# Will this change to a Trainium2 kernel pass its check?

The kernel runs 3 model parts in a row (vitl, musicgen, llama1b) on the 8 cores of one Trainium2 chip. It is written with Tile and Bass and kept as a source tree under src/, which a build step joins into one file. The check builds it, runs it in the instruction-level simulator with the race detector on, and compares the outputs with a reference. The source before the change passes.

## The change

~~~diff
--- a/src/common/attend.py
+++ b/src/common/attend.py
@@ -1,7 +1,8 @@
+from src.common import qkv
 from src.common.shapes import ACT, ALU, AX, NT, T, by_token, narrow, natural
 KEYED = ((6, 0, 1), (2, 3, 4))
 SCALE = 0.125
-def run(k, n, causal):
+def run(k, n, causal, inputs):
     nc, sb, s = k.nc, k.sb, k.s
     q2, kT, p, v, top, topT = (sb[c] for c in ("q2", "kT", "p", "v", "top", "topT"))
     lo = lambda b: 128 * b if causal else 0
@@ -27,16 +28,17 @@
     def weigh(h):
         H = slice(64 * h, 64 * h + 64)
         for b in range(NT):
-            nc.tensor.wait_ge(s.act, n.act + 2 + 3 * h + b)
+            nc.tensor.wait_ge(s.act, n.act + 3 + 3 * h + b)
             nc.tensor.matmul(k.ps[H, 5, lo(b) : T], lhsT=v[:, b, H], rhs=p[:, h, b, lo(b) :], start=b == 0, stop=b == NT - 1)
             t = nc.tensor.matmul(k.ps[H, 6, lo(b) : T], lhsT=sb["ones"][:], rhs=p[:, h, b, lo(b) :], start=b == 0, stop=b == NT - 1)
         return t
-    nc.tensor.wait_ge(s.act, n.act - 1)
+    nc.tensor.wait_ge(s.act, n.act)
     nc.tensor.wait_ge(s.dve, n.dve)
     for h in range(2):
         for i in range(NT):
             scores(h, i)
-    nc.tensor.wait_ge(s.act, n.act)
+    qkv.values(k, inputs, n.pe + 6)
+    nc.tensor.wait_ge(s.act, n.act + 1)
     for i in range(NT):
         t = nc.tensor.transpose(narrow(k, 7)[:, 128 * i : 128 * i + 128], sb["vT"][:, 128 * i : 128 * i + 128], sb["ident"][:])
     t.then_inc(s.pe, 1)
@@ -45,7 +47,7 @@
             nc.tensor.wait_ge(s.dve, n.dve + b)
         keyed(0, b)
     nc.tensor.wait_ge(s.dve, n.dve + 3)
-    nc.tensor.wait_ge(s.act, n.act + 1)
+    nc.tensor.wait_ge(s.act, n.act + 2)
     turn_top(0)
     keyed(1, 0)
     nc.tensor.wait_ge(s.dve, n.dve + 5)
@@ -66,7 +68,7 @@
         nc.vector.wait_ge(s.pe, n.pe + 3 * h + i + 1)
         nc.vector.reduce_max(top[:, h, i : i + 1], k.ps[:, 3 * h + i, :w], axis=AX.X).then_inc(s.dve, 1)
     def topT_out(h):
-        nc.vector.wait_ge(s.pe, n.pe + 8 + 4 * h)
+        nc.vector.wait_ge(s.pe, n.pe + 9 + 4 * h)
         nc.vector.tensor_copy(topT[:, h, :], narrow(k, 7)[0:3, 512 + 128 * h : 640 + 128 * h]).then_inc(s.dve, 1)
     for i in range(NT):
         maxima(0, i)
@@ -76,17 +78,17 @@
     maxima(1, 2)
     topT_out(1)
     nc.vector.wait_ge(s.gp, n.gp)
-    nc.vector.wait_ge(s.act, n.act + 9)
+    nc.vector.wait_ge(s.act, n.act + 10)
     nc.vector.tensor_tensor(by_token(sb["mixT"][:]), natural(k.ps[:, 5, :T]), natural(sb["rec"][:]), ALU.mult).then_inc(s.dve, 1)
-    nc.scalar.wait_ge(s.pe, n.pe + 7)
+    nc.scalar.wait_ge(s.pe, n.pe + 8)
     nc.scalar.copy(v[:], narrow(k, 7)[:, 0:T].rearrange("p (i e) -> p i e", i=NT)).then_inc(s.act, 1)
     for h in range(2):
         for b in range(NT):
-            nc.scalar.wait_ge(s.pe, n.pe + 9 + 4 * h + b)
+            nc.scalar.wait_ge(s.pe, n.pe + 10 + 4 * h + b)
             nc.scalar.activation(p[:, h, b, lo(b) :], k.ps[:, KEYED[h][b], lo(b) : T], ACT.Exp, scale=SCALE).then_inc(s.act, 1)
-    nc.scalar.wait_ge(s.pe, n.pe + 16)
+    nc.scalar.wait_ge(s.pe, n.pe + 17)
     nc.scalar.activation(sb["rec"][:], k.ps[:, 6, :T], ACT.Ln).then_inc(s.act, 1)
-    nc.scalar.wait_ge(s.act, n.act + 8)
+    nc.scalar.wait_ge(s.act, n.act + 9)
     nc.scalar.activation(sb["rec"][:], sb["rec"][:], ACT.Exp, scale=-1.0).then_inc(s.act, 1)
-    return n._replace(pe=n.pe + 16, act=n.act + 9, dve=n.dve + 9)
+    return n._replace(pe=n.pe + 17, act=n.act + 10, dve=n.dve + 9)
 
--- a/src/common/qkv.py
+++ b/src/common/qkv.py
@@ -1,32 +1,49 @@
+from typing import Any, NamedTuple
 from src.common.sems import RING
 from src.common.shapes import ACT, ALU, KT, T, natural
-def run(k, n, w, first, rhs, order, when, banks, bias=None):
+Q, K, V = 4, 5, 6
+class Inputs(NamedTuple):
+    w: Any
+    first: int
+    rhs: Any
+    order: Any
+    when: dict
+    bias: Any = None
+def products(k, x, j, bank, part):
+    nc, s = k.nc, k.s
+    for a in range(KT)[part]:
+        kk = x.order[a]
+        if j == 0:
+            for sem, value in x.when.get(kk, ()):
+                nc.tensor.wait_ge(sem, value)
+        src, acc = x.rhs(kk), k.ps[:, bank, :T]
+        acc = natural(acc) if len(src.shape) > 2 else acc
+        t = nc.tensor.matmul(acc, lhsT=k.sb[x.w[j]][:, kk, :], rhs=src, start=a == 0, stop=a == KT - 1)
+    return t
+def leave(k, x, engine, dst, src, j, rows):
+    nc = k.nc
+    if x.bias is None:
+        return nc.scalar.copy(dst, src) if engine == "act" else nc.vector.tensor_copy(dst, src)
+    b = x.bias[rows, j : j + 1]
+    if engine == "act":
+        return nc.scalar.activation(dst, src, ACT.Identity, bias=b)
+    return nc.vector.tensor_scalar(dst, src, b, None, ALU.add)
+def run(k, n, x):
     nc, sb, s = k.nc, k.sb, k.s
-    for j, name in enumerate(w):
-        nc.tensor.wait_ge(s.load[(first + j) % RING], 16 * ((first + j) // RING + 1))
-        for a, kk in enumerate(order):
-            if j == 0:
-                for sem, value in when.get(kk, ()):
-                    nc.tensor.wait_ge(sem, value)
-            src, acc = rhs(kk), k.ps[:, banks[j], :T]
-            if len(src.shape) > 2:
-                acc = natural(acc)
-            t = nc.tensor.matmul(acc, lhsT=sb[name][:, kk, :], rhs=src, start=a == 0, stop=a == KT - 1)
-        t.then_inc(s.pe, 1)
-    def leave(engine, dst, src, j, rows):
-        if bias is None:
-            return nc.scalar.copy(dst, src) if engine == "act" else nc.vector.tensor_copy(dst, src)
-        b = bias[rows, j : j + 1]
-        if engine == "act":
-            return nc.scalar.activation(dst, src, ACT.Identity, bias=b)
-        return nc.vector.tensor_scalar(dst, src, b, None, ALU.add)
+    for j, bank, part in ((0, Q, slice(0, 8)), (1, K, slice(0, 8)), (2, V, slice(0, 4))):
+        nc.tensor.wait_ge(s.load[(x.first + j) % RING], 16 * ((x.first + j) // RING + 1))
+        t = products(k, x, j, bank, part)
+        if j < 2:
+            t.then_inc(s.pe, 1)
     nc.scalar.wait_ge(s.pe, n.pe + 1)
     for h in range(2):
         H = slice(64 * h, 64 * h + 64)
-        leave("act", sb["q2"][H, h, :], k.ps[H, banks[0], :T], 0, H).then_inc(s.act, 1)
+        leave(k, x, "act", sb["q2"][H, h, :], k.ps[H, Q, :T], 0, H).then_inc(s.act, 1)
     nc.vector.wait_ge(s.pe, n.pe + 2)
-    leave("dve", sb["kT"][:], k.ps[:, banks[1], :T], 1, slice(0, 128)).then_inc(s.dve, 1)
-    nc.scalar.wait_ge(s.pe, n.pe + 3)
-    leave("act", sb["vT"][:], k.ps[:, banks[2], :T], 2, slice(0, 128)).then_inc(s.act, 1)
-    return n._replace(pe=n.pe + 3, act=n.act + 3, dve=n.dve + 1)
+    leave(k, x, "dve", sb["kT"][:], k.ps[:, K, :T], 1, slice(0, 128)).then_inc(s.dve, 1)
+    return n._replace(pe=n.pe + 2, act=n.act + 2, dve=n.dve + 1)
+def values(k, x, pe):
+    products(k, x, 2, V, slice(4, 8)).then_inc(k.s.pe, 1)
+    k.nc.scalar.wait_ge(k.s.pe, pe + 1)
+    leave(k, x, "act", k.sb["vT"][:], k.ps[:, V, :T], 2, slice(0, 128)).then_inc(k.s.act, 1)
 
--- a/src/musicgen/attention.py
+++ b/src/musicgen/attention.py
@@ -6,8 +6,9 @@
 def run(k, n):
     s, sb = k.s, k.sb
     warm.idle(k, 12)
-    n = qkv.run(k, n, ("m_wq", "m_wk", "m_wv"), cfg.WQ, lambda kk: tile(k, cfg.GATHER_IN, kk), PIECE_TILES[0] + PIECE_TILES[1], arrivals(k, cfg.GATHER_IN), (4, 5, 6))
-    n = attend.run(k, n, causal=True)
+    x = qkv.Inputs(("m_wq", "m_wk", "m_wv"), cfg.WQ, lambda kk: tile(k, cfg.GATHER_IN, kk), PIECE_TILES[0] + PIECE_TILES[1], arrivals(k, cfg.GATHER_IN))
+    n = qkv.run(k, n, x)
+    n = attend.run(k, n, True, x)
     k.nc.gpsimd.wait_ge(s.dve, n.dve)
     exchange.scatter(k, sb["mixall1"][:, :384].rearrange("p (r l) -> p r l", r=8), sb["mixT"][:], s.mix[1], M_MIX, "R p S t -> S p R t")
     return n
--- a/src/vitl/attention.py
+++ b/src/vitl/attention.py
@@ -6,9 +6,10 @@
 def run(k, n):
     s, sb = k.s, k.sb
     when = {kk: [(s.act, n.act - 3 + count(kk, 0)) if e == 0 else (s.dve, n.dve - 5 + count(kk, 1))] for kk, e in enumerate(LEAVE)}
-    n = qkv.run(k, n, ("v_wq", "v_wk", "v_wv"), cfg.WQ, lambda kk: sb["hT"][:, kk, :], range(KT), when, (4, 5, 6), bias=sb["vcol"][:, 16:19])
+    x = qkv.Inputs(("v_wq", "v_wk", "v_wv"), cfg.WQ, lambda kk: sb["hT"][:, kk, :], range(KT), when, sb["vcol"][:, 16:19])
+    n = qkv.run(k, n, x)
     n = consts.build_picks(k, n)
-    n = attend.run(k, n, causal=False)
+    n = attend.run(k, n, False, x)
     k.nc.gpsimd.wait_ge(s.dve, n.dve)
     k.nc.gpsimd.wait_ge(s.entered, 16)
     exchange.scatter(k, sb["mixall0"][:, :384].rearrange("p (r l) -> p r l", r=8), sb["mixT"][:], s.mix[0], V_MIX, "R p S t -> S p R t")
~~~

## Review

The diff moves the second half of the V product into attend.run, between the scores and the transposes, and shifts the semaphore counts there. What is the full order of matmuls, banks and waits in src/common/attend.py before the change?

~~~text
$ cat -n src/common/attend.py | sed -n '1,80p'
1	from src.common.shapes import ACT, ALU, AX, NT, T, by_token, narrow, natural
2	KEYED = ((6, 0, 1), (2, 3, 4))
3	SCALE = 0.125
4	def run(k, n, causal):
5	    nc, sb, s = k.nc, k.sb, k.s
6	    q2, kT, p, v, top, topT = (sb[c] for c in ("q2", "kT", "p", "v", "top", "topT"))
7	    lo = lambda b: 128 * b if causal else 0
8	    def scores(h, i):
9	        w = 128 * (i + 1) if causal else T
10	        bank = k.ps[:, 3 * h + i, :]
11	        t = nc.tensor.matmul(bank[:, :w], lhsT=q2[:, h, 128 * i : 128 * i + 128], rhs=kT[:, :w], start=True, stop=not causal)
12	        if causal:
13	            t = nc.tensor.matmul(bank[:, 128 * i : w], lhsT=sb["ident"][:], rhs=sb["mask_qk"][:], start=False, stop=True)
14	        t.then_inc(s.pe, 1)
15	    def keyed(h, b):
16	        bank = k.ps[:, KEYED[h][b], :]
17	        nc.tensor.matmul(bank[:, lo(b) : T], lhsT=kT[:, 128 * b : 128 * b + 128], rhs=q2[:, h, lo(b) :], start=True, stop=False)
18	        if causal:
19	            nc.tensor.matmul(bank[:, lo(b) : lo(b) + 128], lhsT=sb["ident"][:], rhs=sb["mask_kq"][:], start=False, stop=False)
20	    def fold(h, b):
21	        bank = k.ps[:, KEYED[h][b], :]
22	        for i in range(lo(b) // 128, NT):
23	            t = nc.tensor.matmul(bank[:, 128 * i : 128 * i + 128], lhsT=sb["minus3"][:, i, :], rhs=topT[:, h, :], start=False, stop=i == NT - 1)
24	        t.then_inc(s.pe, 1)
25	    def turn_top(h):
26	        nc.tensor.transpose(narrow(k, 7)[0:3, 512 + 128 * h : 640 + 128 * h], top[:, h, 0:3], sb["ident"][:]).then_inc(s.pe, 1)
27	    def weigh(h):
28	        H = slice(64 * h, 64 * h + 64)
29	        for b in range(NT):
30	            nc.tensor.wait_ge(s.act, n.act + 2 + 3 * h + b)
31	            nc.tensor.matmul(k.ps[H, 5, lo(b) : T], lhsT=v[:, b, H], rhs=p[:, h, b, lo(b) :], start=b == 0, stop=b == NT - 1)
32	            t = nc.tensor.matmul(k.ps[H, 6, lo(b) : T], lhsT=sb["ones"][:], rhs=p[:, h, b, lo(b) :], start=b == 0, stop=b == NT - 1)
33	        return t
34	    nc.tensor.wait_ge(s.act, n.act - 1)
35	    nc.tensor.wait_ge(s.dve, n.dve)
36	    for h in range(2):
37	        for i in range(NT):
38	            scores(h, i)
39	    nc.tensor.wait_ge(s.act, n.act)
40	    for i in range(NT):
41	        t = nc.tensor.transpose(narrow(k, 7)[:, 128 * i : 128 * i + 128], sb["vT"][:, 128 * i : 128 * i + 128], sb["ident"][:])
42	    t.then_inc(s.pe, 1)
43	    for b in range(NT):
44	        if b:
45	            nc.tensor.wait_ge(s.dve, n.dve + b)
46	        keyed(0, b)
47	    nc.tensor.wait_ge(s.dve, n.dve + 3)
48	    nc.tensor.wait_ge(s.act, n.act + 1)
49	    turn_top(0)
50	    keyed(1, 0)
51	    nc.tensor.wait_ge(s.dve, n.dve + 5)
52	    for b in range(NT):
53	        fold(0, b)
54	    keyed(1, 1)
55	    nc.tensor.wait_ge(s.dve, n.dve + 6)
56	    keyed(1, 2)
57	    nc.tensor.wait_ge(s.dve, n.dve + 7)
58	    turn_top(1)
59	    nc.tensor.wait_ge(s.dve, n.dve + 8)
60	    for b in range(NT):
61	        fold(1, b)
62	    weigh(0)
63	    weigh(1).then_inc(s.pe, 1)
64	    def maxima(h, i):
65	        w = 128 * (i + 1) if causal else T
66	        nc.vector.wait_ge(s.pe, n.pe + 3 * h + i + 1)
67	        nc.vector.reduce_max(top[:, h, i : i + 1], k.ps[:, 3 * h + i, :w], axis=AX.X).then_inc(s.dve, 1)
68	    def topT_out(h):
69	        nc.vector.wait_ge(s.pe, n.pe + 8 + 4 * h)
70	        nc.vector.tensor_copy(topT[:, h, :], narrow(k, 7)[0:3, 512 + 128 * h : 640 + 128 * h]).then_inc(s.dve, 1)
71	    for i in range(NT):
72	        maxima(0, i)
73	    maxima(1, 0)
74	    topT_out(0)
75	    maxima(1, 1)
76	    maxima(1, 2)
77	    topT_out(1)
78	    nc.vector.wait_ge(s.gp, n.gp)
79	    nc.vector.wait_ge(s.act, n.act + 9)
80	    nc.vector.tensor_tensor(by_token(sb["mixT"][:]), natural(k.ps[:, 5, :T]), natural(sb["rec"][:]), ALU.mult).then_inc(s.dve, 1)
~~~

Lines 8 to 62 put the six scores in banks 0 to 5 and keyed(0, 0) in bank 6, so an open V group in bank 6 lies between. Open hazards: rhs or weight bytes overwritten before the late V half, open accumulation, counts. Where else in src/ do hT, GATHER_IN, vT, m_wv, v_wv or WQ appear?

~~~text
$ grep -rnE 'hT"|GATHER_IN|"vT"|[mv]_wv|\bWQ\b' src
src/vitl/config.py:2:X, WQ, WO, WUP, WDN = 0, 3, 6, 10, 12
src/vitl/norm_in.py:48:            a.activation(sb["hT"][:, kk, :], src, ACT.Identity, bias=bias, scale=gain).then_inc(s.act, 1)
src/vitl/norm_in.py:50:            v.tensor_scalar(sb["hT"][:, kk, :], src, gain, bias, ALU.mult, ALU.add).then_inc(s.dve, 1)
src/vitl/plan.py:8:    "v_wq": ([128, KT, 128], BF, 0), "v_wk": ([128, KT, 128], BF, 2 * KB), "v_wv": ([128, KT, 128], BF, 4 * KB),
src/vitl/plan.py:17:    "x": ([128, NT, D], BF, X_AT), "xn": ([128, NT, D], BF, XN_AT), "hT": ([128, KT, T], BF, HT_AT)}
src/vitl/plan.py:21:    out += [Load(cfg.WQ + j, sb["v_w" + c][:], tiles(io["vitl_w_" + c])) for j, c in enumerate("qkv")]
src/vitl/attention.py:9:    n = qkv.run(k, n, ("v_wq", "v_wk", "v_wv"), cfg.WQ, lambda kk: sb["hT"][:, kk, :], range(KT), when, (4, 5, 6), bias=sb["vcol"][:, 16:19])
src/musicgen/config.py:4:WQ, WO, WCQ, WCO, WUP, WDN = 17, 20, 24, 28, 32, 34
src/musicgen/config.py:6:GATHER_IN, GATHER_MLP, REDUCE = 2, 4, 3
src/musicgen/norm_in.py:9:    send(k, n, "mine1", cfg.GATHER_IN, M_AG)
src/musicgen/plan.py:9:    "m_wq": ([128, KT, 128], BF, 41 * KB), "m_wk": ([128, KT, 128], BF, 43 * KB), "m_wv": ([128, KT, 128], BF, 45 * KB),
src/musicgen/plan.py:26:    out = [Load(cfg.WQ + j, sb["m_w" + c][:], tiles(io["musicgen_w_" + c])) for j, c in enumerate("qkv")]
src/musicgen/attention.py:9:    n = qkv.run(k, n, ("m_wq", "m_wk", "m_wv"), cfg.WQ, lambda kk: tile(k, cfg.GATHER_IN, kk), PIECE_TILES[0] + PIECE_TILES[1], arrivals(k, cfg.GATHER_IN), (4, 5, 6))
src/common/plan.py:10:    ("q2", [128, 2, T], BF), ("kT", [128, T], BF), ("vT", [128, T], BF), ("v", [128, NT, 128], BF),
src/common/attend.py:41:        t = nc.tensor.transpose(narrow(k, 7)[:, 128 * i : 128 * i + 128], sb["vT"][:, 128 * i : 128 * i + 128], sb["ident"][:])
src/common/qkv.py:30:    leave("act", sb["vT"][:], k.ps[:, banks[2], :T], 2, slice(0, 128)).then_inc(s.act, 1)
~~~

The grep lists vitl/plan.py, musicgen/plan.py and common/plan.py as placing hT, the weights and the attention tiles. Open: a tile written between the scores and the late V half could share bytes with hT, the gather or a V weight; which tiles does src/common/plan.py stack with the attention tiles that line 10 names?

~~~text
$ cat -n src/common/plan.py | sed -n '1,70p'
1	from src.common import arena
2	from src.common.arena import BF, FP
3	from src.common.sems import AG_SLOTS, RS_SLOTS
4	from src.common.shapes import CORES, D, HALF, KT, NT, OWN, T
5	ROWS = [
6	    ("hg", [128, HALF], BF), ("stats", [128, 12], FP), ("mv", [128, 8], FP), ("scale", [128, 128], BF),
7	    ("mine0", [128, KT, OWN], BF), ("mine1", [128, KT, OWN], BF), ("hi", [128, HALF], BF), ("lo", [128, HALF], BF),
8	    ("y0", [128, HALF], BF), ("y1", [128, HALF], BF),
9	    *((f"gain{i}", [128, HALF], BF) for i in range(4)), *((f"shift{i}", [8, 128], BF) for i in range(4)),
10	    ("q2", [128, 2, T], BF), ("kT", [128, T], BF), ("vT", [128, T], BF), ("v", [128, NT, 128], BF),
11	    ("top", [128, 2, 4], BF), ("topT", [3, 2, 128], BF), ("p", [128, 2, NT, T], BF), ("rec", [128, T], FP), ("mixT", [128, CORES, OWN], BF),
12	    ("mixall0", [128, CORES * OWN + 16], BF), ("mixall1", [128, CORES * OWN + 16], BF),
13	    ("hid", [128, 4, T], BF), ("sig", [128, 2, T], BF), ("part", [128, NT, D], BF),
14	    *((f"ag{i}", [128, CORES, 4, OWN], BF) for i in range(AG_SLOTS)),
15	    *((f"rs{i}", [128, D], BF) for i in range(RS_SLOTS)),
16	    ("y0all", [128, NT, D], BF),
17	]
18	TABLE, LAYERS = arena.stack(arena.STATE, ROWS)
~~~

The grep puts hT at HT_AT and v_wv at 4 KB in src/vitl/plan.py, lines 8 and 17, and the V weight load at line 21. Which tiles share those bytes?

~~~text
$ cat -n src/vitl/plan.py | sed -n '1,50p'
1	from src.common import arena
2	from src.common.arena import BF, FP, KB
3	from src.common.plan import LAYERS
4	from src.common.shapes import D, HALF, KT, NT, T
5	from src.common.stream import Load, columns, tiles
6	from src.vitl import config as cfg
7	WEIGHTS = {
8	    "v_wq": ([128, KT, 128], BF, 0), "v_wk": ([128, KT, 128], BF, 2 * KB), "v_wv": ([128, KT, 128], BF, 4 * KB),
9	    "v_wo": ([128, KT, D], BF, 6 * KB), "v_wup": ([128, KT, 512], BF, 22 * KB), "v_wdn": ([128, 4, D], BF, 30 * KB),
10	}
11	X_AT, XN_AT, HT_AT = LAYERS, LAYERS + 6 * KB, LAYERS + 12 * KB
12	OTHERS, END = arena.stack(LAYERS + 18 * KB, [
13	    ("own", [128, HALF], BF), ("vp", [23, 128], BF), ("vcol", [128, 24], FP), ("bup_s", [128, 4], FP),
14	    ("st_in", [128, NT, 12], FP), ("mv_in", [128, NT, 4], FP),
15	    ("v_bo", [2, HALF], BF), ("v_bdn", [2, HALF], BF)])
16	TABLE = WEIGHTS | OTHERS | {
17	    "x": ([128, NT, D], BF, X_AT), "xn": ([128, NT, D], BF, XN_AT), "hT": ([128, KT, T], BF, HT_AT)}
18	def loads(k):
19	    sb, io = k.sb, k.io
20	    out = [Load(cfg.X + i, sb["x"][:, i, :], io["vitl_x"][128 * i : 128 * i + 128, :]) for i in range(NT)]
21	    out += [Load(cfg.WQ + j, sb["v_w" + c][:], tiles(io["vitl_w_" + c])) for j, c in enumerate("qkv")]
22	    out += columns(cfg.WO, sb["v_wo"][:], tiles(io["vitl_w_o"]), 4)
23	    return out + columns(cfg.WUP, sb["v_wup"][:], tiles(io["vitl_w_up"]), 2) + columns(cfg.WDN, sb["v_wdn"][:], tiles(io["vitl_w_down"]), 2)
24	def vectors_in(k):
25	    vp, io = k.sb["vp"], k.io
26	    row = lambda v: v.rearrange("(k p) -> k p", p=128)
27	    at = {"g_a": 0, "b_a": 8, "b_q": 16, "b_k": 17, "b_v": 18, "b_up": 19}
28	    return [(vp[r : r + io["vitl_" + c].shape[0] // 128, :], row(io["vitl_" + c])) for c, r in at.items()]
29	def vectors_mid(k):
30	    io, sb = k.io, k.sb
31	    gain = io["vitl_g_m"].rearrange("(n f) -> n f", n=2)
32	    out = [(sb["gain0"][64 * n : 64 * n + 64, :], gain[n : n + 1, :].broadcast_to([64, HALF])) for n in range(2)]
33	    out.append((sb["shift0"][:], io["vitl_b_m"].rearrange("(k p) -> k p", p=128)))
34	    return out + [(sb["v_" + c][:], io["vitl_b_" + d].rearrange("(n f) -> n f", n=2)) for c, d in (("bo", "o"), ("bdn", "down"))]
~~~

The grep puts m_wv at 45 KB in src/musicgen/plan.py, line 9, and the q, k, v loads at line 26. Which tiles share those bytes?

~~~text
$ cat -n src/musicgen/plan.py | sed -n '1,60p'
1	from src.common import arena
2	from src.common.arena import BF, KB
3	from src.common.plan import LAYERS
4	from src.common.shapes import CORES, D, HALF, KT, NT, OWN
5	from src.common.stream import Load, columns, tiles
6	from src.musicgen import config as cfg
7	WEIGHTS = {
8	    "m_wck": ([128, cfg.MK, 128], BF, 38 * KB), "m_wcv": ([128, cfg.MK, 128], BF, 38 * KB + 1536),
9	    "m_wq": ([128, KT, 128], BF, 41 * KB), "m_wk": ([128, KT, 128], BF, 43 * KB), "m_wv": ([128, KT, 128], BF, 45 * KB),
10	    "m_wo": ([128, KT, D], BF, 47 * KB), "m_wcq": ([128, KT, D], BF, 63 * KB), "m_wco": ([128, KT, D], BF, 79 * KB),
11	    "m_wup": ([128, KT, 512], BF, 96 * KB), "m_wdn": ([128, 4, D], BF, 104 * KB),
12	}
13	OTHERS, END = arena.stack(LAYERS, [
14	    ("mem", [128, 128 * cfg.MK], BF), ("memT", [128, cfg.MK, 128], BF), ("kvmine", [128, 2, 128], BF),
15	    ("kv", [128, CORES, 2, 128], BF), ("cq", [128, CORES, 2, 64], BF), ("cp", [128, CORES, 2, OWN], BF),
16	    ("ctop", [128, CORES], BF), ("ctopT", [CORES, 2, 64], BF), ("crec", [128, CORES, OWN], arena.FP),
17	    ("cmix", [128, CORES * OWN + 16], BF), ("y1all", [128, NT, D], BF)])
18	TABLE = WEIGHTS | OTHERS
19	def loads_source(k):
20	    sb, io = k.sb, k.io
21	    return [Load(cfg.WCK, sb["m_wck"][:], tiles(io["musicgen_w_ck"])), Load(cfg.WCV, sb["m_wcv"][:], tiles(io["musicgen_w_cv"])),
22	            Load(cfg.MEM, sb["mem"][:], io["musicgen_mem"])]
23	def loads(k):
24	    sb, io = k.sb, k.io
25	    some = lambda at, c, count: columns(at, sb["m_w" + c][:], tiles(io["musicgen_w_" + {"dn": "down"}.get(c, c)]), count)
26	    out = [Load(cfg.WQ + j, sb["m_w" + c][:], tiles(io["musicgen_w_" + c])) for j, c in enumerate("qkv")]
27	    return out + some(cfg.WO, "o", 4) + some(cfg.WCQ, "cq", 4) + some(cfg.WCO, "co", 4) + some(cfg.WUP, "up", 2) + some(cfg.WDN, "dn", 2)
28	def vectors(k):
29	    io, sb, out = k.io, k.sb, []
30	    for i, c in enumerate("acm"):
31	        gain = io["musicgen_g_" + c].rearrange("(n f) -> n f", n=2)
32	        out += [(sb[f"gain{i + 1}"][64 * h : 64 * h + 64, :], gain[h : h + 1, :].broadcast_to([64, HALF])) for h in range(2)]
33	        out.append((sb[f"shift{i + 1}"][:], io["musicgen_b_" + c].rearrange("(k p) -> k p", p=128)))
34	    return out
~~~

The three plans show distinct V weight offsets (4 KB and 45 KB) and no WEIGHTS overlap; gather slots ag are counted by AG_SLOTS. For tile and arrivals in the diff, and for the load ring: where do they come from, and who else calls qkv, attend, build_picks and idle?

~~~text
$ grep -rnE 'PIECE_TILES|AG_SLOTS|RING\b|arrivals|build_picks|def idle|qkv\.|attend\.run|def tile\b|attention\.run|mlp\.run|GATHER_MLP|warm\.' src
src/vitl/attention.py:9:    n = qkv.run(k, n, ("v_wq", "v_wk", "v_wv"), cfg.WQ, lambda kk: sb["hT"][:, kk, :], range(KT), when, (4, 5, 6), bias=sb["vcol"][:, 16:19])
src/vitl/attention.py:10:    n = consts.build_picks(k, n)
src/vitl/attention.py:11:    n = attend.run(k, n, causal=False)
src/musicgen/cross.py:1:from src.common.norm_rows import PIECE_TILES
src/musicgen/cross.py:2:from src.common.sems import RING
src/musicgen/cross.py:5:ORDER = PIECE_TILES[0] + PIECE_TILES[1]
src/musicgen/cross.py:13:            nc.tensor.wait_ge(s.load[load % RING], 16 * (load // RING + 1))
src/musicgen/config.py:6:GATHER_IN, GATHER_MLP, REDUCE = 2, 4, 3
src/musicgen/source.py:2:from src.common.sems import MISC, RING
src/musicgen/source.py:8:        nc.tensor.wait_ge(s.load[load % RING], 16 * (load // RING + 1))
src/musicgen/mlp.py:11:    n = mlp.up(k, n, "m_wup", cfg.WUP, 2, cfg.GATHER_MLP, leave)._replace(act=n.act + 4)
src/musicgen/mlp.py:12:    n = mlp.down(k, n, "m_wdn", cfg.WDN, 2, cfg.REDUCE, M_RS, lambda m: (s.act, n.act - 3 + m), piece_in=cfg.GATHER_MLP, tell=False)
src/musicgen/attention.py:2:from src.common.gather import arrivals, tile
src/musicgen/attention.py:3:from src.common.norm_rows import PIECE_TILES
src/musicgen/attention.py:8:    warm.idle(k, 12)
src/musicgen/attention.py:9:    n = qkv.run(k, n, ("m_wq", "m_wk", "m_wv"), cfg.WQ, lambda kk: tile(k, cfg.GATHER_IN, kk), PIECE_TILES[0] + PIECE_TILES[1], arrivals(k, cfg.GATHER_IN), (4, 5, 6))
src/musicgen/attention.py:10:    n = attend.run(k, n, causal=True)
src/musicgen/project_cross.py:12:    send(k, n, "mine1", cfg.GATHER_MLP, M_AG2)
src/schedule.py:27:        warm.idle(k, 24)
src/schedule.py:34:        n = v_attention.run(k, n)
src/schedule.py:35:        warm.idle(k, 9)
src/schedule.py:41:        n = v_mlp.run(k, n)
src/schedule.py:58:        n = m_attention.run(k, n)
src/schedule.py:59:        warm.idle(k, 8)
src/schedule.py:69:        n = m_mlp.run(k, n)
src/schedule.py:86:        warm.idle(k, 9)
src/common/warm.py:2:def idle(k, products, bank=BANK):
src/common/norm_rows.py:3:PIECE_TILES = ((0, 1, 4, 5), (2, 3, 6, 7))
src/common/norm_rows.py:32:    warm.idle(k, 6)
src/common/stream.py:2:from src.common.sems import RING
src/common/stream.py:14:        if n >= RING:
src/common/stream.py:15:            k.nc.sync.wait_ge(k.s.load[n % RING], 16 * (n // RING))
src/common/stream.py:16:        k.nc.sync.dma_start(out=dst, in_=src).then_inc(k.s.load[n % RING], 16)
src/common/mlp.py:2:from src.common.norm_rows import PIECE_TILES
src/common/mlp.py:3:from src.common.sems import AG_SLOTS, RING, RS_SLOTS
src/common/mlp.py:8:    warm.idle(k, 11)
src/common/mlp.py:11:        slot = (piece + a) % AG_SLOTS
src/common/mlp.py:12:        nc.tensor.wait_ge(s.ag[slot], 16 * ((piece + a) // AG_SLOTS + 1))
src/common/mlp.py:15:                nc.tensor.wait_ge(s.load[load % RING], 16 * (load // RING + 1))
src/common/mlp.py:17:            for q, kk in enumerate(PIECE_TILES[a]):
(69 lines in all)
~~~

The grep places tile and arrivals in src/common/gather.py by import, and shows stream.py, lines 14 to 16, waiting on load semaphores for ring reuse; the values of AG_SLOTS and RING did not show. Which slot holds each piece of GATHER_IN, and which wait guards that slot's reuse?

~~~text
$ cat -n src/common/gather.py | sed -n '1,60p'
1	from src.common import exchange
2	from src.common.norm_rows import PIECE_TILES
3	from src.common.sems import AG_SLOTS
4	from src.common.shapes import by_token
5	def send(k, n, mine, piece, which):
6	    nc, s, sb = k.nc, k.s, k.sb
7	    for a, (sem, value) in enumerate(((s.act, n.act), (s.dve, n.dve))):
8	        slot = (piece + a) % AG_SLOTS
9	        nc.gpsimd.wait_ge(sem, value)
10	        nc.gpsimd.wait_ge(s.entered, 16)
11	        if piece + a >= AG_SLOTS:
12	            nc.gpsimd.wait_ge(s.ag_free, 16 * ((piece + a) // AG_SLOTS))
13	        exchange.gather(k, sb[f"ag{slot}"][:], sb[mine][:, 4 * a : 4 * a + 4, :], s.ag[slot], which, "R p q l -> S p R q l")
14	def tile(k, piece, kk):
15	    a = 0 if kk in PIECE_TILES[0] else 1
16	    return by_token(k.sb[f"ag{(piece + a) % AG_SLOTS}"][:, :, PIECE_TILES[a].index(kk), :])
17	def arrivals(k, piece):
18	    return {PIECE_TILES[a][0]: [(k.s.ag[(piece + a) % AG_SLOTS], 16 * ((piece + a) // AG_SLOTS + 1))] for a in range(2)}
~~~

The same grep shows src/schedule.py calling v_attention.run at line 34 and m_attention.run at line 58 with warm.idle after them. Which work is placed on the engines around and between the attention steps?

~~~text
$ cat -n src/schedule.py | sed -n '1,80p'
1	from concourse import bass
2	from src.common import consts, exchange, mlp, outputs, stream, warm
3	from src.common.section import close, section
4	from src.common.sems import L_AG, L_FIN, L_RS, M_AG, M_AG2, M_MIX, M_RS, MISC, ROWS, V_AG, V_MIX, V_RS
5	from src.common.shapes import HALF, J, NT
6	from src.llama1b import config as l_cfg, down as l_down, gate_up as l_gate_up, norm as l_norm, plan as l_plan
7	from src.musicgen import attention as m_attention, config as m_cfg, cross as m_cross, mlp as m_mlp, norm_in as m_norm
8	from src.musicgen import out as m_out, plan as m_plan, project as m_project, project_cross as m_project_cross, source as m_source
9	from src.vitl import attention as v_attention, config as v_cfg, mlp as v_mlp, norm_in as v_norm, out as v_out, plan as v_plan, project as v_project
10	EXP_LN = "natural_log_exp_and_others"
11	def own_rows(k):
12	    pid = k.nc.gpsimd.partition_id()
13	    x, own = k.io["vitl_x"], k.sb["own"]
14	    return [(own[64 * h + J * i : 64 * h + J * i + J, :], x[bass.ds(pid * J + 128 * i, J), HALF * h : HALF * h + HALF]) for i in range(NT) for h in range(2)]
15	def loads(k):
16	    return stream.check(v_plan.loads(k) + m_plan.loads_source(k) + m_plan.loads(k) + l_plan.loads(k))
17	def vitl(k, n, w):
18	    nc, s = k.nc, k.s
19	    with section(k, "vitl", s.done[0]):
20	        stream.vectors(k, nc.scalar, v_cfg.VEC_IN, v_plan.vectors_in(k))
21	        nc.scalar.preload_act_table_set(EXP_LN)
22	        stream.issue(k, w[0:8])
23	        n = consts.build(k, n)
24	        stream.issue(k, w[8:16])
25	        stream.vectors(k, nc.sync, v_cfg.VEC_MID, v_plan.vectors_mid(k))
26	        nc.tensor.wait_ge(s.dve, 1)
27	        warm.idle(k, 24)
28	        n = v_norm.run(k, n)
29	        stream.vectors(k, nc.gpsimd, v_cfg.VEC_OWN, own_rows(k))
30	        nc.gpsimd.wait_ge(s.vec[v_cfg.VEC_OWN], 96)
31	        nc.gpsimd.wait_ge(s.pe, n.pe)
32	        exchange.tell(k, s.entered, release=[k.sb["x"][:], k.sb["xn"][:]])
33	        stream.issue(k, w[16:17], after=[(s.pe, n.pe)])
34	        n = v_attention.run(k, n)
35	        warm.idle(k, 9)
36	        stream.issue(k, w[17:22], after=[(s.sent[V_MIX], 16)])
37	        n = v_project.run(k, n)
38	        n = m_source.run(k, n)
39	        stream.issue(k, w[22:25], after=[(s.sent[V_AG], 32)])
40	        stream.vectors(k, nc.sync, m_cfg.VEC, m_plan.vectors(k))
41	        n = v_mlp.run(k, n)
42	        stream.issue(k, w[25:27], after=[(s.sent[V_RS], 48)])
43	        n = v_out.run(k, n)
44	        close(k, n)
45	    return n
46	def musicgen(k, n, w):
47	    nc, s = k.nc, k.s
48	    with section(k, "musicgen", s.done[1], [(s.stored[0], "y0all")]):
49	        n = m_norm.run(k, n)
50	        mlp.emptied(k, 0)
51	        nc.gpsimd.wait_ge(s.ag[3], 16)
52	        m_source.send(k)
53	        for which, count in ((V_MIX, 16), (V_AG, 32), (V_RS, 48)):
54	            nc.gpsimd.wait_ge(s.sent[which], count)
55	        nc.gpsimd.memset(k.sb["y1all"][:], 0.0).then_inc(s.gp, 1)
56	        n = n._replace(gp=n.gp + 1)
57	        stream.issue(k, w[27:33], after=[(s.sent[M_AG], 32)])
58	        n = m_attention.run(k, n)
59	        warm.idle(k, 8)
60	        stream.issue(k, w[33:40], after=[(s.sent[M_MIX], 16)])
61	        nc.gpsimd.wait_ge(s.mix[1], 16)
62	        outputs.send(k, "y0", "y0all", s.rows[0])
63	        n = m_project.run(k, n)
64	        n = m_cross.queries(k, n)
65	        n = m_cross.run(k, n)
66	        n = m_project_cross.run(k, n)
67	        outputs.await_rows(k, s.rows[0], s.stored[0])
68	        stream.issue(k, w[40:45], after=[(s.sent[M_AG2], 32)])
69	        n = m_mlp.run(k, n)
70	        stream.issue(k, w[45:48], after=[(s.sent[M_RS], 48)])
71	        stream.vectors(k, nc.sync, l_cfg.VEC, l_plan.vectors(k))
72	        n = m_out.run(k, n)
73	        close(k, n)
74	    return n
75	def llama1b(k, n, w):
76	    nc, s = k.nc, k.s
77	    chunks = range(l_cfg.CHUNKS)
78	    with section(k, "llama1b", s.done[2], [(s.stored[1], "y1all")] + [(s.stored[2 + c], f"y2_{c}") for c in chunks]):
79	        n = l_norm.run(k, n)
80	        mlp.emptied(k, m_cfg.REDUCE)
~~~

The grep shows src/vitl/attention.py, line 10, moving n through build_picks between the two steps; its body, the bank of warm.idle and the slot constants did not show. Which counters does build_picks advance, and what are BANK, AG_SLOTS and RING?

~~~text
$ grep -rnE 'BANK|AG_SLOTS, |AG_SLOTS =|RING =|RING, |KT, |^D, |HALF =|build_picks|minus3|_replace\(|gp=|s\.gp,' src/common
src/common/warm.py:1:BANK = 7
src/common/warm.py:2:def idle(k, products, bank=BANK):
src/common/section.py:17:    nc.gpsimd.wait_ge(s.gp, n.gp)
src/common/arena.py:7:BANKS = 8
src/common/arena.py:12:        self.psum = nc.alloc_psum_tensor("banks", [128, BANKS, 512], F32)
src/common/norm_rows.py:22:    v.wait_ge(s.gp, n.gp + 2)
src/common/norm_rows.py:27:    nc.gpsimd.tensor_scalar(mv[low, 2:3], mv[low, 1:2], eps, None, ALU.add).then_inc(s.gp, 1)
src/common/norm_rows.py:28:    nc.gpsimd.wait_ge(s.gp, n.gp + 1)
src/common/norm_rows.py:29:    nc.gpsimd.tensor_tensor(mv[low, 3:4], mv[low, 2:3], sb["neghalf"][low, :], ALU.pow).then_inc(s.gp, 1)
src/common/norm_rows.py:46:    return n._replace(pe=n.pe + 2, act=n.act + 1, dve=n.dve + 8, gp=n.gp + 2)
src/common/norm_rows.py:52:    return n._replace(act=n.act + 1, dve=n.dve + 1)
src/common/mlp.py:3:from src.common.sems import AG_SLOTS, RING, RS_SLOTS
src/common/mlp.py:24:    return n._replace(pe=n.pe + 4)
src/common/mlp.py:57:    return n._replace(pe=n.pe + 6, act=n.act + 3, dve=n.dve + 3)
src/common/mlp.py:66:    return n._replace(pe=n.pe + 1)
src/common/rows.py:2:from src.common.shapes import HALF, KT, OWN, half
src/common/rows.py:3:BANK = 0
src/common/rows.py:7:        nc.tensor.matmul(k.ps[:, BANK, :], lhsT=sb["ident"][:], rhs=sb[t][:], start=a == 0, stop=False)
src/common/rows.py:9:        nc.tensor.matmul(k.ps[:, BANK, :], lhsT=sb["half2"][:].rearrange("q n l -> q (n l)"), rhs=sb[bias][:], start=False, stop=False)
src/common/rows.py:16:            t = nc.tensor.matmul(k.ps[half(h), BANK, :], lhsT=sb[src][:, OWN * kk : OWN * kk + 64],
src/common/rows.py:19:    return n._replace(pe=n.pe + 1)
src/common/consts.py:7:    ("picks", [128, NT, 64], BF), ("half2", [2, 2, 64], BF), ("sel8", [8, 4, 2, 64], BF), ("minus3", [3, 3, 128], BF),
src/common/consts.py:16:    for name in ("half2", "minus3", "mask_qk", "mask_kq", "sel8", "minus8", "q2"):
src/common/consts.py:19:    g.memset(c["neghalf"][:], -0.5).then_inc(s.gp, 1)
src/common/consts.py:20:    g.wait_ge(s.gp, n.gp + 1)
src/common/consts.py:21:    g.affine_select(c["ident"][:], c["ident"][:], [[-1, 128]], ALU.not_equal, 1.0, base=0, channel_multiplier=1).then_inc(s.gp, 1)
src/common/consts.py:22:    diagonal(nc, c["minus3"][:], [[-1, 3], [0, 128]], -1.0)
src/common/consts.py:28:    t.then_inc(s.gp, 1)
src/common/consts.py:37:    return n._replace(gp=n.gp + 3, dve=n.dve + 2)
src/common/consts.py:38:def build_picks(k, n):
src/common/consts.py:49:    return n._replace(dve=n.dve + 1)
src/common/plan.py:3:from src.common.sems import AG_SLOTS, RS_SLOTS
src/common/plan.py:4:from src.common.shapes import CORES, D, HALF, KT, NT, OWN, T
src/common/plan.py:7:    ("mine0", [128, KT, OWN], BF), ("mine1", [128, KT, OWN], BF), ("hi", [128, HALF], BF), ("lo", [128, HALF], BF),
src/common/sems.py:2:RING = 8
src/common/sems.py:3:AG_SLOTS = 4
src/common/sems.py:31:        pe=own("pe"), act=own("act"), dve=own("dve"), gp=own("gp"),
src/common/attend.py:23:            t = nc.tensor.matmul(bank[:, 128 * i : 128 * i + 128], lhsT=sb["minus3"][:, i, :], rhs=topT[:, h, :], start=False, stop=i == NT - 1)
src/common/attend.py:78:    nc.vector.wait_ge(s.gp, n.gp)
src/common/attend.py:91:    return n._replace(pe=n.pe + 16, act=n.act + 9, dve=n.dve + 9)
(43 lines in all)
~~~

gather.py, lines 14 to 18, with AG_SLOTS 4 puts GATHER_IN 2 in slots 2 and 3; schedule.py, line 32, releases x and xn, not hT. Line 12 of gather.py guards reuse with ag_free, whose writer is not yet seen. Does src/common/mlp.py free a gather slot, and after which PE count?

~~~text
$ cat -n src/common/mlp.py | sed -n '6,64p'
6	def up(k, n, w, first, parts, piece, leave):
7	    nc, sb, s = k.nc, k.sb, k.s
8	    warm.idle(k, 11)
9	    nc.tensor.wait_ge(s.dve, n.dve)
10	    for a in range(2):
11	        slot = (piece + a) % AG_SLOTS
12	        nc.tensor.wait_ge(s.ag[slot], 16 * ((piece + a) // AG_SLOTS + 1))
13	        if a == 0:
14	            for load in range(first, first + parts):
15	                nc.tensor.wait_ge(s.load[load % RING], 16 * (load // RING + 1))
16	        for m in range(4):
17	            for q, kk in enumerate(PIECE_TILES[a]):
18	                t = nc.tensor.matmul(natural(k.ps[:, 3 + m, :T]), lhsT=sb[w][:, kk, 128 * m : 128 * m + 128],
19	                                     rhs=by_token(sb[f"ag{slot}"][:, :, q, :]), start=a + q == 0, stop=a * q == 3)
20	            if a:
21	                t.then_inc(s.pe, 1)
22	    for m in range(4):
23	        leave(m)
24	    return n._replace(pe=n.pe + 4)
25	def down(k, n, w, first, parts, piece, which, hidden, piece_in, tell):
26	    nc, sb, s = k.nc, k.sb, k.s
27	    for load in range(first, first + parts):
28	        nc.tensor.wait_ge(s.load[load % RING], 16 * (load // RING + 1))
29	    if tell:
30	        nc.gpsimd.wait_ge(s.pe, n.pe)
31	        exchange.tell(k, s.ag_free, release=[sb[f"ag{piece_in % AG_SLOTS}"][:], sb[f"ag{(piece_in + 1) % AG_SLOTS}"][:]])
32	    def product(i, h, m):
33	        return nc.tensor.matmul(k.ps[:, DOWN[2 * i + h], :], lhsT=sb["hid"][:, m, 128 * i : 128 * i + 128], rhs=sb[w][:, m, HALF * h : HALF * h + HALF], start=m == 0, stop=m == 3)
34	    for h in range(2):
35	        for m in range(3):
36	            if h == 0:
37	                nc.tensor.wait_ge(*hidden(m))
38	            product(0, h, m)
39	    nc.tensor.wait_ge(*hidden(3))
40	    for i in range(NT):
41	        for h in range(2):
42	            for m in range(3 if i == 0 else 0, 4):
43	                t = product(i, h, m)
44	            t.then_inc(s.pe, 1)
45	            bank = k.ps[:, DOWN[2 * i + h], :]
46	            engine, copy, sem = (nc.vector, nc.vector.tensor_copy, s.dve) if h == 0 else (nc.scalar, nc.scalar.copy, s.act)
47	            engine.wait_ge(s.pe, n.pe + 2 * i + h + 1)
48	            copy(sb["part"][:, i, HALF * h : HALF * h + HALF], bank).then_inc(sem, 1)
49	        nc.gpsimd.wait_ge(s.dve, n.dve + i + 1)
50	        nc.gpsimd.wait_ge(s.act, n.act + i + 1)
51	        slot = (piece + i) % RS_SLOTS
52	        if piece + i >= RS_SLOTS:
53	            nc.gpsimd.wait_ge(s.rs_free, 16 * ((piece + i) // RS_SLOTS))
54	        exchange.scatter(k, sb[f"rs{slot}"][:], sb["part"][:, i, :], s.rs[slot], which, "R (S j) c -> S (R j) c")
55	    nc.tensor.wait_ge(s.dve, n.dve + 1)
56	    warm.idle(k, 8)
57	    return n._replace(pe=n.pe + 6, act=n.act + 3, dve=n.dve + 3)
58	def collect(k, n, piece):
59	    nc, sb, s = k.nc, k.sb, k.s
60	    slots = [(piece + i) % RS_SLOTS for i in range(NT)]
61	    for i, slot in enumerate(slots):
62	        nc.tensor.wait_ge(s.rs[slot], 16 * ((piece + i) // RS_SLOTS + 1))
63	        for h in range(2):
64	            t = nc.tensor.matmul(k.ps[64 * h : 64 * h + 64, 0, :], lhsT=sb["picks"][:, i, :], rhs=sb[f"rs{slot}"][:, HALF * h : HALF * h + HALF], start=False, stop=i == NT - 1)
~~~

The grep over src/common puts build_picks at src/common/consts.py, lines 38 to 49, advancing only dve by 1 in its return. It runs between the first V half and the scores in vitl. Which engines does it use, does it wait on a PE or ACT count of n, and what does it write?

~~~text
$ cat -n src/common/consts.py | sed -n '1,50p'
1	from src.common import arena
2	from src.common.arena import BF, FP
3	from src.common.shapes import ALU, AX, J, NT
4	NEG = -(2.0 ** 100)
5	TABLE, _END = arena.stack(arena.CONSTS, [
6	    ("ident", [128, 128], BF), ("mask_qk", [128, 128], BF), ("mask_kq", [128, 128], BF), ("ones", [128, 64], BF),
7	    ("picks", [128, NT, 64], BF), ("half2", [2, 2, 64], BF), ("sel8", [8, 4, 2, 64], BF), ("minus3", [3, 3, 128], BF),
8	    ("minus8", [8, 8, 128], BF), ("pick16", [128, 32], BF), ("odd", [128, 2, 32], BF), ("neghalf", [128, 1], FP), ("zeros", [128, 512], BF)])
9	assert _END <= arena.STATE
10	def diagonal(nc, t, pattern, value):
11	    nc.gpsimd.affine_select(t, t, pattern, ALU.not_equal, value, base=0, channel_multiplier=1)
12	def build(k, n):
13	    nc, c, s = k.nc, k.sb, k.s
14	    g = nc.gpsimd
15	    g.memset(c["ident"][:], 0.0)
16	    for name in ("half2", "minus3", "mask_qk", "mask_kq", "sel8", "minus8", "q2"):
17	        g.memset(c[name][:], 0.0)
18	    g.memset(c["y0all"][:], 0.0)
19	    g.memset(c["neghalf"][:], -0.5).then_inc(s.gp, 1)
20	    g.wait_ge(s.gp, n.gp + 1)
21	    g.affine_select(c["ident"][:], c["ident"][:], [[-1, 128]], ALU.not_equal, 1.0, base=0, channel_multiplier=1).then_inc(s.gp, 1)
22	    diagonal(nc, c["minus3"][:], [[-1, 3], [0, 128]], -1.0)
23	    diagonal(nc, c["half2"][:], [[-1, 2], [0, 64]], 1.0)
24	    diagonal(nc, c["minus8"][:], [[-1, 8], [0, 128]], -1.0)
25	    diagonal(nc, c["sel8"][:], [[-1, 4], [-4, 2], [0, 64]], 1.0)
26	    for q, name in ((1, "mask_qk"), (-1, "mask_kq")):
27	        t = g.affine_select(c[name][:], c[name][:], [[-q, 128]], ALU.is_ge, NEG, base=0, channel_multiplier=q)
28	    t.then_inc(s.gp, 1)
29	    v = nc.vector
30	    v.memset(c["zeros"][:], 0.0).then_inc(s.dve, 1)
31	    v.memset(c["ones"][:], 1.0)
32	    for name in ("mixall0", "mixall1"):
33	        v.memset(c[name][:, 384:], 0.0)
34	    for name in ("picks", "pick16", "odd", "own"):
35	        t = v.memset(c[name][:], 0.0)
36	    t.then_inc(s.dve, 1)
37	    return n._replace(gp=n.gp + 3, dve=n.dve + 2)
38	def build_picks(k, n):
39	    nc, c, s = k.nc, k.sb, k.s
40	    v = nc.vector
41	    with nc.allow_low_precision("sums of one 1 and zeros"):
42	        for i in range(NT):
43	            v.reduce_sum(c["picks"][:, i, J * i : J * i + J], c["ident"][:].rearrange("p (r j) -> p j r", j=J), axis=AX.X)
44	        v.reduce_sum(c["pick16"][:, :16].rearrange("p (i j) -> p i j", j=8), c["ident"][:].rearrange("p (i r j) -> p i j r", i=2, j=8), axis=AX.X)
45	    for h in range(2):
46	        src = c["ident"][:, 64 * h : 64 * h + 32].rearrange("p (i j o) -> p i j o", i=2, o=2)[:, :, :, 1]
47	        t = v.tensor_copy(c["odd"][:, h, :16].rearrange("p (i j) -> p i j", j=8), src)
48	    t.then_inc(s.dve, 1)
49	    return n._replace(dve=n.dve + 1)
~~~

The diff adds a class, module names Q, K and V and a typing import to qkv.py, and src/build.py joins modules into one file. Also, the writer of ag_free needs a full list. Which lines in src/ handle imports in the joining, and which name ag_free or NamedTuple?

~~~text
$ grep -rnE 'ag_free|NamedTuple|^from typing|ImportFrom|ast\.|exec\(|__name__|startswith|^import |SimpleNamespace|def tell|ModuleType' src
src/common/stream.py:1:from typing import Any, NamedTuple
src/common/stream.py:3:class Load(NamedTuple):
src/common/mlp.py:31:        exchange.tell(k, s.ag_free, release=[sb[f"ag{piece_in % AG_SLOTS}"][:], sb[f"ag{(piece_in + 1) % AG_SLOTS}"][:]])
src/common/exchange.py:8:def tell(k, sem, release=()):
src/common/sems.py:1:from typing import Any, NamedTuple
src/common/sems.py:6:class Sems(NamedTuple):
src/common/sems.py:16:    ag_free: Any
src/common/sems.py:36:        ag=[far(f"ag{i}") for i in range(AG_SLOTS)], ag_free=far("ag_free"),
src/common/shapes.py:1:from typing import Any, NamedTuple
src/common/shapes.py:18:class Counts(NamedTuple):
src/common/shapes.py:23:class Kit(NamedTuple):
src/common/gather.py:12:            nc.gpsimd.wait_ge(s.ag_free, 16 * ((piece + a) // AG_SLOTS))
src/build.py:8:import ast
src/build.py:9:import json
src/build.py:10:import sys
src/build.py:15:FUNCS = (ast.FunctionDef, ast.AsyncFunctionDef, ast.Lambda)
src/build.py:16:COMPS = (ast.ListComp, ast.SetComp, ast.DictComp, ast.GeneratorExp)
src/build.py:28:        if isinstance(n, (ast.FunctionDef, ast.AsyncFunctionDef, ast.ClassDef)):
src/build.py:30:        elif isinstance(n, (ast.Import, ast.ImportFrom)):
src/build.py:33:            todo += [x for x in ast.walk(n) if isinstance(x, ast.NamedExpr)]
src/build.py:34:        elif not isinstance(n, ast.Lambda):
src/build.py:35:            if isinstance(n, ast.Name) and not isinstance(n.ctx, ast.Load):
src/build.py:37:            if isinstance(n, (ast.ExceptHandler, ast.MatchAs, ast.MatchStar)) and n.name:
src/build.py:39:            todo += ast.iter_child_nodes(n)
src/build.py:46:        self.tree = ast.parse(self.text, str(path_of(name)))
src/build.py:49:        for n in ast.walk(self.tree):
src/build.py:50:            ours = isinstance(n, ast.ImportFrom) and (n.level or (n.module or "").split(".")[0] == "src")
src/build.py:51:            ours = ours or isinstance(n, ast.Import) and any(a.name.split(".")[0] == "src" for a in n.names)
src/build.py:57:                    if isinstance(n, ast.Import):
src/build.py:65:            elif isinstance(n, ast.ImportFrom) and n.module == "__future__":
src/build.py:86:        if isinstance(n, ast.Attribute) and isinstance(n.value, ast.Name) and n.value.id in self.modules and not local(n.value.id):
src/build.py:87:            assert isinstance(n.ctx, ast.Load) and n.lineno == n.end_lineno, f"{at}: not supported"
src/build.py:92:        if isinstance(n, ast.Name):
src/build.py:98:        if isinstance(n, (ast.Import, ast.ImportFrom)):
src/build.py:107:        if isinstance(n, ast.Global):
src/build.py:110:        if isinstance(n, (ast.FunctionDef, ast.AsyncFunctionDef, ast.ClassDef)) and not local(n.name) and n.name in self.own:
src/build.py:112:            self.edit(n.lineno, line.index(n.name.encode(), line.index(b"class " if isinstance(n, ast.ClassDef) else b"def ", n.col_offset) + 4), n.name, self.prefix + n.name)
src/build.py:122:            mine -= {g for x in ast.walk(n) if isinstance(x, ast.Global) for g in x.names}
src/build.py:126:        elif isinstance(n, ast.ClassDef):
src/build.py:133:            mine = {x.id for g in n.generators for x in ast.walk(g.target) if isinstance(x, ast.Name)}
(43 lines in all)
~~~

The last grep answered: ag_free is named in mlp.py line 31, sems.py and gather.py line 12; NamedTuple classes already exist in stream.py, sems.py and shapes.py. mlp.py line 30 waits for n.pe, and build_picks works on the vector engine, writing picks, pick16 and odd. The renaming body in build.py was not read. Does the check accept the counts and the split group?

## Verdict

1. The change runs four V products before the scores and four after; the vT copy moves into attend. Formerly the V group ended in qkv.run.
2. PE counts after the new base: scores 1 to 6, V 7, transposes 8, top 9 and 13, folds 10 to 12 and 14 to 16, weigh 17. ACT: vT 1, v 2, p 3 to 8, Ln 9, Exp 10. Shifted waits match; totals stay 19 and 12. No cycle: V needs no later ACT step.
3. Bank 6, the weightiest risk: scores use banks 0 to 5 (attend.py 8 to 14), transposes bank 7, and keyed(0, 0) bank 6 follows the wait for vT. Groups in different banks already interleave in lines 50 to 61.
4. Inputs: GATHER_IN 2 uses slots 2 and 3 (gather.py 14 to 18); both arrivals are waited for in Q. GATHER_MLP 4 uses 0 and 1. mlp.py 29 to 31 frees slots after PE count n.pe. hT starts at LAYERS + 12 KB; schedule.py 32 releases x and xn. Loads 17 to 21 wait for V_MIX, which follows weigh. build_picks writes neither hT nor PSUM.
5. V weight waits precede the first half. Open but light: the llama1b placement and the build.py renaming body were not read; likely harmless.

Forecast: passes.

## The check

~~~text
tile_stack_vitl_musicgen_llama1b.py: 40 modules, 1227 lines
Relative error of output 0 in the simulator: 3.888e-03
Relative error of output 1 in the simulator: 6.328e-03
Relative error of output 2 in the simulator: 7.626e-03
1 passed
~~~

## What the pass rests on

The check passed with all three outputs close, so the split group and shifted counts held. The wait for n.act + 1 before the transposes guards vT and bank 6. If it is lowered, the transposes should read vT early: where does the library report an uninitialized read, and where a RaceCondition?

~~~text
$ grep -rnE 'ninitialized|potentially conflicting|RaceCondition|race_detect' lib/concourse
(library or docs, not printed)
~~~

The verdict named the wait for vT as the guard of bank 6 as well. Before that wait is lowered, which wait_ge lines on the PE and ACT engines does src/common/attend.py now hold, and which of them waits for vT?

~~~text
$ grep -rnE '(tensor|scalar)\.wait_ge|qkv\.values' src/common/attend.py
31:            nc.tensor.wait_ge(s.act, n.act + 3 + 3 * h + b)
35:    nc.tensor.wait_ge(s.act, n.act)
36:    nc.tensor.wait_ge(s.dve, n.dve)
40:    qkv.values(k, inputs, n.pe + 6)
41:    nc.tensor.wait_ge(s.act, n.act + 1)
47:            nc.tensor.wait_ge(s.dve, n.dve + b)
49:    nc.tensor.wait_ge(s.dve, n.dve + 3)
50:    nc.tensor.wait_ge(s.act, n.act + 2)
53:    nc.tensor.wait_ge(s.dve, n.dve + 5)
57:    nc.tensor.wait_ge(s.dve, n.dve + 6)
59:    nc.tensor.wait_ge(s.dve, n.dve + 7)
61:    nc.tensor.wait_ge(s.dve, n.dve + 8)
83:    nc.scalar.wait_ge(s.pe, n.pe + 8)
87:            nc.scalar.wait_ge(s.pe, n.pe + 10 + 4 * h + b)
89:    nc.scalar.wait_ge(s.pe, n.pe + 17)
91:    nc.scalar.wait_ge(s.act, n.act + 9)
~~~

The first listing pointed to race_detector.pyi, lines 41 to 54, and to bass_interp.py, lines 579 and 680, where race batches are flushed and a crash is classed as a race; it did not show which comes first. attend.py line 41 is the one wait for vT. Where does bass_interp.py flush race batches?

~~~text
$ grep -rnE 'ninitialized|flush_race_detector|race_detector_batch' lib/concourse/bass_interp.py
(library or docs, not printed)
~~~

The listing shows race messages held in batches and flushed at lines such as 999 and 1052 of bass_interp.py; it did not show where uninitialized reads are checked. With the wait lowered to n.act, which kind of failure does the check report, and in which section?

The wait at attend.py line 41 keeps the PE from transposing vT until the ACT has copied the finished V sum out of bank 6. The change put the last four V products directly ahead of it. Lowered to n.act, the wait is already met by line 35, and the transposes follow the products at once. In the vitl section vT has not been written by then, so the PE likely reads unwritten bytes; keyed(0, 0) also likely overwrites bank 6 while the ACT reads it.

~~~diff
--- a/src/common/attend.py
+++ b/src/common/attend.py
@@ -38,7 +38,7 @@
         for i in range(NT):
             scores(h, i)
     qkv.values(k, inputs, n.pe + 6)
-    nc.tensor.wait_ge(s.act, n.act + 1)
+    nc.tensor.wait_ge(s.act, n.act)
     for i in range(NT):
         t = nc.tensor.transpose(narrow(k, 7)[:, 128 * i : 128 * i + 128], sb["vT"][:, 128 * i : 128 * i + 128], sb["ident"][:])
     t.then_inc(s.pe, 1)
~~~

The likely failure is a bad read: the transposes in the vitl section likely read vT as uninitialized before the ACT copy has written it, and that check likely stops the run before the race detector names the same missing order.

~~~text
tile_stack_vitl_musicgen_llama1b.py: 40 modules, 1227 lines
E   concourse.bass_interp.WorkerRaceCondition: Worker process crashed during simulation: 1 (exit code 1), 2 (exit code 1), 3 (exit code 1), 4 (exit code 1), 5 (exit code 1), 6 (exit code 1), 7 (exit code 1), 8 (exit code 1)
E   Worker 1 raised bass_rust.PsumBankConflict: PSUM bank conflict (core 0): Activation READ(banks) and the earlier PE WRITE(banks) both use PSUM bank 6, partitions 0-31, and nothing orders them: the earlier instruction is PE instruction #83 and engine Activation is only synchronized with PE instructions through #79. Two engines may not access one 2048-byte PSUM bank within the same 32-partition quadrant at the same time, reads included and whether or not their bytes overlap (here partitions 0-127 on PE and 0-127 on Activation): the bank is one single-ported RAM per partition and the hardware does not arbitrate. On trn2 the NEFF runs to completion and NRT reports TRAINIUM_NC_ERROR_TYPE_PSUM_COLLISION (NRT_EXEC_COMPLETED_WITH_ERR, code 1004), a colliding read can return corrupted data and a colliding Activation or DVE write is mostly dropped; measured for every pairing of a PE write, an Activation read or write and a DVE read or write in one block, clean across quadrants and across banks. Order the two with a semaphore wait, or put them on different banks. (neuron-cc's scheduler fence
E   Prior Instruction I-454 :  PE Matmult out=[dt.float32@banks_set+3072:[[4096, 128], [1, 384]]] in=[dt.bfloat16@timed_kernel/q2_125_set:[[768, 128], [1, 384]], dt.bfloat16@timed_kernel/kT_126_set:[[384, 128], [1, 128]]] start_tensor_calc=True stop_tensor_calc=False tile_size=(128, 128) tile_position=(0, 0)  layer=timed_kernel
E   Current Instruction I-449 : ACT Activation wait:S[pe]>=13 out=[dt.bfloat16@timed_kernel/vT_127_set:[[384, 128], [1, 384]]] in=[dt.float32@banks_set+3072:[[4096, 128], [1, 384]], dt.float32@timed_kernel/vcol_156_set+18:[[24, 128], [1, 1]], 1, 0] func=ActivationFunctionType.Identity  update:S[act]++1 layer=timed_kernel
E   Prior WRITE AP: PhysicalAccessPattern(ap=[[4096, 128], [1, 384]], offset=3072, dtype=dt.float32, dynamic_ap_info=None, memref='banks', memsetref='banks_set', shape_register=None, bass_ap=None)
E   Current READ AP: PhysicalAccessPattern(ap=[[4096, 128], [1, 384]], offset=3072, dtype=dt.float32, dynamic_ap_info=None, memref='banks', memsetref='banks_set', shape_register=None, bass_ap=None)
E   Prior Instruction Traceback:
E     File "test_sim_stack_vitl_musicgen_llama1b.py", line 1161, in test_tile_stack_vitl_musicgen_llama1b
E       _rtest()
E     File "test_sim_stack_vitl_musicgen_llama1b.py", line 867, in test_tile_stack_vitl_musicgen_llama1b
E       _ret = tile_stack_vitl_musicgen_llama1b_kernel(tc, ins, outs)
E     File "src/main.py:20, in tile_stack_vitl_musicgen_llama1b_kernel
E       schedule__run(common_shapes__Kit(tc, nc, common_sems__allocate(tc), sb, arena.psum, io), common_shapes__Counts(), outs)
E     File "src/schedule.py:99, in schedule__run
E       n = schedule__vitl(k, n, w)
E     File "src/schedule.py:34, in schedule__vitl
E       n = vitl_attention__run(k, n)
E     File "src/vitl/attention.py:12, in vitl_attention__run
E       n = common_attend__run(k, n, False, x)
E     File "src/common/attend.py:48, in common_attend__run
E       keyed(0, b)
E     File "src/common/attend.py:18, in keyed
E       nc.tensor.matmul(bank[:, lo(b) : common_shapes__T], lhsT=kT[:, 128 * b : 128 * b + 128], rhs=q2[:, h, lo(b) :], start=True, stop=False)
E   Current Instruction Traceback:
E     File "test_sim_stack_vitl_musicgen_llama1b.py", line 1161, in test_tile_stack_vitl_musicgen_llama1b
E       _rtest()
E     File "test_sim_stack_vitl_musicgen_llama1b.py", line 867, in test_tile_stack_vitl_musicgen_llama1b
E       _ret = tile_stack_vitl_musicgen_llama1b_kernel(tc, ins, outs)
E     File "src/main.py:20, in tile_stack_vitl_musicgen_llama1b_kernel
E       schedule__run(common_shapes__Kit(tc, nc, common_sems__allocate(tc), sb, arena.psum, io), common_shapes__Counts(), outs)
E     File "src/schedule.py:99, in schedule__run
E       n = schedule__vitl(k, n, w)
E     File "src/schedule.py:34, in schedule__vitl
E       n = vitl_attention__run(k, n)
E     File "src/vitl/attention.py:12, in vitl_attention__run
E       n = common_attend__run(k, n, False, x)
E     File "src/common/attend.py:40, in common_attend__run
E       common_qkv__values(k, inputs, n.pe + 6)
E     File "src/common/qkv.py:48, in common_qkv__values
E       common_qkv__leave(k, x, "act", k.sb["vT"][:], k.ps[:, common_qkv__V, :common_shapes__T], 2, slice(0, 128)).then_inc(k.s.act, 1)
E     File "src/common/qkv.py:29, in common_qkv__leave
E       return nc.scalar.activation(dst, src, common_shapes__ACT.Identity, bias=b)
E   (The other workers' errors are in this exception's `raised`, and on stderr.)
1 failed
~~~

## Why

The changed kernel leaves the V sum open in bank 6 while the six scores use banks 0 to 5. In src/common/attend.py, line 41, the PE then waits for n.act + 1, the ACT copy of bank 6 into vT, before the transposes and keyed(0, 0), which writes bank 6. With that wait lowered to n.act, worker 1 raised PsumBankConflict in the vitl section: nothing ordered the ACT read for vT with keyed(0, 0)'s write. The runs do not isolate the other shifted counts or the gather slots.

The verdict held; the guess for the lowered wait slipped in putting an uninitialized read of vT first, whereas the printed error is the conflict on bank 6.

In these versions, bank 6 held where the PE waited for the vT copy before keyed(0, 0), and failed where that wait was lowered.

Read before the verdict: src/common/attend.py:1-80, src/common/plan.py:1-70, src/vitl/plan.py:1-50, src/musicgen/plan.py:1-60, src/common/gather.py:1-60, src/schedule.py:1-80, src/common/mlp.py:6-64, src/common/consts.py:1-50.
